# Will this change to a Trainium2 kernel pass its check?

The kernel runs 3 model parts in a row (amd135, samvit, qwen05) on the 8 cores of one Trainium2 chip. It is written with Tile and Bass and kept as a source tree under src/, which a build step joins into one file. The check builds it, runs it in the instruction-level simulator with the race detector on, and compares the outputs with a reference. The source before the change passes.

## The change

~~~diff
--- a/src/amd135/mlp.py
+++ b/src/amd135/mlp.py
@@ -47,7 +47,7 @@
 def act(k, r):
     t, s, a = k.t, k.s, k.act
     a.wait_ge(s.rs, 2 * r + 2)
-    a.wait_ge(s.hk, 8 * r)
+    a.wait_ge(s.hk, 8)
     for j in range(UNITS + 1):
         if j < UNITS:
             a.wait_ge(s.gu, 8 * r + 2 * j + 1)
--- a/src/common/arena.py
+++ b/src/common/arena.py
@@ -86,8 +86,8 @@
     ("yb", [7, 16], BF, "@pT+3904"),
     ("yo", [896], BF, "@pT+4160"),
     ("tabA", [384], F32, "@hidT"),
-    ("tabB", [512], F32, "@hidT+1536"),
-    ("tq", [1], F32, "@hidT+3584"),
+    ("tabB", [512], F32, "@mix"),
+    ("tq", [1], F32, "@mix+2048"),
     ("cs2", [2, 32], BF, None),
     ("knock", [16], BF, None),
     ("knocks", [8, 16], BF, None),
--- a/src/common/consts.py
+++ b/src/common/consts.py
@@ -96,7 +96,7 @@
         k.sp.dma_start(t.hank32[32 * a : 32 * a + 32], src).then_inc(s.lh, 16)
 def spread_bias(k):
     t, s = k.t, k.s
-    k.pool.wait_ge(s.kl, 12)
+    k.pool.wait_ge(s.kl, 6)
     k.pool.wait_ge(s.lh, 32)
     for a in range(2):
         for i in range(4):
--- a/src/schedule.py
+++ b/src/schedule.py
@@ -40,13 +40,13 @@
     consts.load_turns(k)
     stream.fill_all(k, 1, first[1:3], used[1:])
     consts.load_masks(k)
+    consts.load_bias(k)
     gather.fetch(k, 0)
     stream.fill_all(k, 3, first[3:], used[3:])
     stream.fill_all(k, LOADS, second[0:3], used[LOADS:])
     gather.fetch(k, 1)
     stream.fill_all(k, LOADS + 3, second[3:], used[LOADS + 3 :])
     consts.load_later(k)
-    consts.load_bias(k)
     n, loads = sam_config.FIRST_LOAD, list(sam_plan.loads(k))
     stream.fill_all(k, n, loads[0:3], used[n:])
     k.sp.wait_ge(s.pvd, 24)
@@ -76,7 +76,7 @@
             if r == 0:
                 consts.build_masks(k)
             gather.keys_and_values(k, r)
-            if r == 1:
+            if r == 0:
                 consts.spread_bias(k)
             attend.emit(k, r)
             weight = lambda c, r=r: stream.row(k, *plan.narrow(r, plan.WO + c), 768)
~~~

## Review

The change moves tabB and tq in the arena, lowers the kl wait, raises the hk wait of act in round 0 from 0 to 8 and moves the bias load and spread earlier. Which tensors lie at mix, hidT and nearby in src/common/arena.py?

~~~text
$ cat -n src/common/arena.py | sed -n '1,80p'
1	from concourse import mybir
2	from src.common.kinds import BF, F32, P
3	BYTES = {BF: 2, F32: 4}
4	RING, SLOT = 10, 6144
5	ROWS = [
6	    ("ring", [RING, SLOT], BF, None),
7	    ("kg", [8, 768], BF, None),
8	    ("vg", [8, 780], BF, None),
9	    ("kt", [6, 1024], BF, None),
10	    ("eye", [3, P], BF, None),
11	    ("mask", [8, 64], BF, None),
12	    ("maskw", [2, P], BF, None),
13	    ("vecs", [96], F32, None),
14	    ("brow", [768], BF, None),
15	    ("cs", [4, 32], F32, None),
16	    ("csr", [4, 32], F32, None),
17	    ("hank", [2, 6, 256], BF, None),
18	    ("turn", [5, P], BF, None),
19	    ("ones", [P], BF, None),
20	    ("ones32", [P], F32, None),
21	    ("mnew", [14], BF, None),
22	    ("tabT", [640], F32, None),
23	    ("vrow", [P], BF, None),
24	    ("gains", [76], BF, None),
25	    ("x", [768], F32, None),
26	    ("xb", [768], BF, None),
27	    ("hT", [6, P], BF, None),
28	    ("ra", [768], BF, None),
29	    ("rb", [768], BF, None),
30	    ("kr", [768], BF, None),
31	    ("qr", [768], BF, None),
32	    ("kT", [6, P], BF, None),
33	    ("vA", [12, 65], BF, None),
34	    ("qT", [6, P], BF, None),
35	    ("mE", [3, 66], BF, None),
36	    ("mL", [6], BF, None),
37	    ("mT", [3, P], BF, None),
38	    ("pT", [4, 2, 512], BF, None),
39	    ("rs4", [3, 4], F32, None),
40	    ("mix", [768], BF, None),
41	    ("mixT", [6, P], BF, None),
42	    ("sg", [2, 512], BF, "@pT"),
43	    ("hid", [2, 768], BF, "@pT+4096"),
44	    ("hidT", [24, P], BF, None),
45	    ("stat", [16], F32, None),
46	    ("lnst", [16], F32, None),
47	    ("hank32", [6, 352], BF, "@hidT"),
48	    ("hB", [6, P], BF, "@kr"),
49	    ("rB", [1], F32, None),
50	    ("pr", [768], F32, "@mix"),
51	    ("po", [768], F32, "@ra"),
52	    ("xs", [768], BF, "@qr"),
53	    ("kp", [2, 768], BF, "@kt"),
54	    ("vp", [2, 780], BF, "@kt+3072"),
55	    ("kn", [4, 1024], BF, "@kg"),
56	    ("kpos", [4, 8, P], BF, "@vg"),
57	    ("xq", [896], BF, "@kg+8192"),
58	    ("pgh", [8, 14], BF, "@kg+10240"),
59	    ("pgx", [8, 14], F32, "@kg+10496"),
60	    ("yq", [8, 112], F32, "@kt"),
61	    ("qx", [7, 2], F32, "@pT"),
62	    ("qa", [7, 2], F32, "@pT+64"),
63	    ("qs", [7, 2], F32, "@pT+128"),
64	    ("qm", [8], F32, "@pT+192"),
65	    ("qh", [7, 2], BF, "@pT+256"),
66	    ("qk", [9, 2], BF, "@pT+320"),
67	    ("qc", [30], F32, "@pT+384"),
68	    ("qg", [14, 2], BF, "@pT+512"),
69	    ("qn", [2], BF, "@pT+576"),
70	    ("vt", [P], BF, "@pT+640"),
71	    ("ma", [28], F32, "@pT+896"),
72	    ("mb", [28], F32, "@pT+1024"),
73	    ("mc", [28], BF, "@pT+1152"),
74	    ("nm", [1], F32, "@pT+1216"),
75	    ("d28", [28], BF, "@pT+1280"),
76	    ("qw", [2, 224], BF, "@pT+1344"),
77	    ("qwn", [2, 14], BF, "@pT+2240"),
78	    ("rq", [28], F32, "@pT+2304"),
79	    ("qo", [7, 2], BF, "@pT+2432"),
80	    ("ph", [7, 2], BF, "@pT+2496"),
~~~

The change moves load_bias and spread_bias in src/schedule.py. What is the order of the instruction streams on each engine there?

~~~text
$ cat -n src/schedule.py | sed -n '1,80p'
1	from concourse import mybir
2	from src.amd135 import attend, finish, gather, mlp, plan, qkv
3	from src.amd135.config import EPS, LAYERS, LOADS
4	from src.common import consts, halves, norm, out, pe, stream
5	from src.common.arena import RING
6	from src.common.kinds import BF, CORES, P
7	from src.qwen05 import begin, cache
8	from src.qwen05 import config as q_config
9	from src.qwen05 import finish as q_finish
10	from src.qwen05 import mix as q_mix
11	from src.qwen05 import mlp as q_mlp
12	from src.qwen05 import norm as q_norm
13	from src.qwen05 import out as q_out
14	from src.qwen05 import plan as q_plan
15	from src.qwen05 import qkv as q_qkv
16	from src.qwen05 import scores as q_scores
17	from src.samvit import attend as sam_attend
18	from src.samvit import config as sam_config
19	from src.samvit import finish as sam_finish
20	from src.samvit import mlp as sam_mlp
21	from src.samvit import plan as sam_plan
22	from src.samvit import qkv as sam_qkv
23	from src.samvit import swap
24	AMD135 = """ring kg vg kt eye mask maskw vecs cs csr x xb hT ra rb kr qr kT vA qT mE mL mT pT rs4 mix mixT sg hid hidT stat
25	xs brow hank turn mnew tabT vrow gains hank32 cs2 tq tabB kn hB rB pr po"""
26	SAMVIT = "ring eye vecs brow hank x xb hT kT vA qT mE mT pT rs4 mix mixT hid hidT stat lnst xs kp vp kn kpos xq hB pr po"
27	QWEN05 = """ring eye vecs turn ones ones32 mnew stat kpos xq pgh pgx yq qx qa qs qm qh qk qc qg qn vt ma mb mc nm d28 qw qwn rq qo
28	ph px sq hq yp ys yb yo"""
29	def first_meeting(k):
30	    t, nc = k.t, k.nc
31	    nc.gpsimd.memset(t.knock[:], 0.0)
32	    with k.tc.collective(replica_groups=[list(range(CORES))], shared_outs=[t.knocks[:]], sems=1) as cc:
33	        inc = cc.remote_dma_broadcast_einops(t.knocks[:], t.knock[:], remote_sem=cc.sems[0], repeat="R p f -> S p R f")
34	        cc.wait_inc(cc.sems[0], inc, acquire=[t.knocks[:]], block_collective=True)
35	def feed(k):
36	    s = k.s
37	    used = [None] * RING + plan.used(s, 0) + plan.used(s, 1)
38	    first, second = (list(plan.loads(k, r)) for r in range(LAYERS))
39	    stream.fill_all(k, 0, first[0:1], used)
40	    consts.load_turns(k)
41	    stream.fill_all(k, 1, first[1:3], used[1:])
42	    consts.load_masks(k)
43	    gather.fetch(k, 0)
44	    stream.fill_all(k, 3, first[3:], used[3:])
45	    stream.fill_all(k, LOADS, second[0:3], used[LOADS:])
46	    gather.fetch(k, 1)
47	    stream.fill_all(k, LOADS + 3, second[3:], used[LOADS + 3 :])
48	    consts.load_later(k)
49	    consts.load_bias(k)
50	    n, loads = sam_config.FIRST_LOAD, list(sam_plan.loads(k))
51	    stream.fill_all(k, n, loads[0:3], used[n:])
52	    k.sp.wait_ge(s.pvd, 24)
53	    cache.load(k)
54	def feed_more(k):
55	    s = k.s
56	    used, n, loads = plan.used(s, 0)[5:] + plan.used(s, 1) + sam_plan.used(s), sam_config.FIRST_LOAD, list(sam_plan.loads(k))
57	    k.sp.wait_ge(s.xa, 16)
58	    stream.fill_all(k, n + 3, loads[3:], used)
59	    k.sp.wait_ge(s.lpv, 16)
60	    stream.fill_all(k, q_config.FIRST_LOAD, q_plan.loads(k), used[3:])
61	def amd135(k):
62	    s = k.s
63	    shared = [d[:, :, :] for d in (*k.keys_all[0], *k.keys_all[1], *k.values_all)]
64	    tensors = k.used(AMD135) + shared
65	    with k.tc.tile_critical(done=k.ended(tensors, (s.ep, s.ea, s.ev, s.eg, s.es))):
66	        feed(k)
67	        for r in range(LAYERS):
68	            norm.rms(k, 2 * r, 2 * r, consts.gain(k, 6 * r), EPS)
69	            if r == 0:
70	                consts.build_turns(k)
71	                k.pe.wait_ge(s.ht, 2)
72	                pe.warm(k, 5, 8)
73	            qkv.products(k, r)
74	            qkv.turns(k, r)
75	            qkv.leave(k, r)
76	            if r == 0:
77	                consts.build_masks(k)
78	            gather.keys_and_values(k, r)
79	            if r == 1:
80	                consts.spread_bias(k)
~~~

The change lowers the kl wait in spread_bias. What do the loads in src/common/consts.py wait for and increment?

~~~text
$ cat -n src/common/consts.py | sed -n '1,80p'
1	import numpy as np
2	from concourse import bass
3	from src.common.kinds import ALU, BF, CORES, F32, NEG, P
4	GAINS = [
5	    ("samvit_g_a", 24, 6), ("samvit_b_a", 30, 6), ("samvit_g_m", 36, 6), ("samvit_b_m", 42, 6), ("qwen05_g_a", 60, 7),
6	    ("qwen05_g_m", 67, 7),
7	]
8	CHUNKED = [
9	    ("samvit_b_q", 48, 0, 6), ("samvit_b_k", 54, 6, 6), ("qwen05_b_q", 74, 12, 7), ("qwen05_b_k", 81, 19, 1),
10	    ("qwen05_b_v", 82, 20, 1),
11	]
12	TURNS, NROWS = 21, 23
13	NVEC = 85
14	BROWS = [("samvit_b_v", 0, 1), ("samvit_b_o", 1, 1), ("samvit_b_up", 2, 2), ("samvit_b_down", 4, 1)]
15	def token(i, core):
16	    return 128 * (i // 16) + 16 * core + i % 16
17	def tables(nc):
18	    p = np.arange(P)
19	    eye = np.eye(P, dtype=np.float32)
20	    stack = (p[:, None] % 64 == p[None, :]).astype(np.float32)
21	    a = nc.inline_tensor(np.concatenate([eye, stack, eye[::-1]], axis=1), name="tab_eye")
22	    keys = np.array([token(i, c) for c in range(CORES) for i in range(64)], np.float32)
23	    b = nc.inline_tensor(keys[None, :], name="tab_keys")
24	    e = p % 64
25	    turned, sign = (e + 32) % 64, np.where(e < 32, -1.0, 1.0)
26	    picks = [(e, 1.0), (64 + e, 1.0), (turned, sign), (64 + turned, sign), (p - e + turned, sign)]
27	    d = nc.inline_tensor(np.concatenate([(p[:, None] == q) * f for q, f in picks], axis=1).astype(np.float32), name="tab_turn")
28	    rows = np.array([[[token(i % 64, c)] for i in range(P)] for c in range(CORES)], np.float32)
29	    c = nc.inline_tensor(rows, name="tab_rows")
30	    return a, b, c, d
31	def load(k):
32	    nc, t, ins = k.nc, k.t, k.ins
33	    a, k.tab_keys, k.tab_rows, k.tab_turn = tables(nc)
34	    x = ins["amd135_x"][:, :].rearrange("(j r i) f -> r j i f", r=CORES, i=16)
35	    k.me = nc.sync.partition_id()
36	    nc.sync.dma_start(t.xb[:], x[k.me])
37	    nc.scalar.dma_start(t.tabA[:], a[:, :])
38	    for i, name in enumerate(("amd135_g_a", "amd135_g_m")):
39	        out = t.gains[:, 12 * i : 12 * i + 12].rearrange("p (l c) -> p l c", l=2)
40	        nc.scalar.dma_start(out, ins[name][:, :].rearrange("l (p c) -> p l c", c=6))
41	def build(k):
42	    nc, t = k.nc, k.t
43	    v = nc.vector
44	    v.tensor_copy(t.eye[:], t.tabA[:].rearrange("p (n f) -> p n f", n=3))
45	    v.tensor_copy(t.vecs[:, 0:24], t.gains[:, 0:24])
46	    v.tensor_copy(t.x[:], t.xb[:])
47	    nc.gpsimd.memset(t.stat[:, 15:16], -0.5)
48	    nc.gpsimd.memset(t.vA[:], 1.0)
49	    nc.gpsimd.memset(t.mE[:], 0.0)
50	    nc.gpsimd.memset(t.mT[:], 0.0)
51	    nc.gpsimd.memset(t.pT[:, 1], 0.0)
52	    nc.gpsimd.memset(t.ones[:], 1.0)
53	    nc.gpsimd.memset(t.ones32[:], 1.0)
54	    nc.gpsimd.memset(t.brow[:], 0.0)
55	def load_turns(k):
56	    t, s, ins = k.t, k.s, k.ins
57	    for j, name in enumerate(("amd135_cos", "amd135_sin")):
58	        turn = ins[name][:, :].rearrange("(j r i) f -> r j i f", r=CORES, i=16)
59	        k.sp.dma_start(t.cs2[:, j], turn[k.me]).then_inc(s.lt, 16)
60	def load_masks(k):
61	    t, s = k.t, k.s
62	    k.sp.dma_start(t.tq[:], k.tab_rows[k.me]).then_inc(s.lm, 16)
63	    k.sp.dma_start(t.tabB[:], k.tab_keys[:, :].broadcast_to([P, 512])).then_inc(s.lm, 16)
64	def build_turns(k):
65	    t, s, v = k.t, k.s, k.dve
66	    v.wait_ge(s.lt, 32)
67	    v.tensor_copy(t.cs[:, 0:2], t.cs2[:])
68	    v.tensor_scalar(t.cs[:, 2:4], t.cs2[:], 0.125, None, ALU.mult).then_inc(s.ct, 1)
69	    v.wait_ge(s.ct, 1)
70	def build_masks(k):
71	    t, s, v = k.t, k.s, k.dve
72	    v.wait_ge(s.lm, 32)
73	    v.tensor_scalar(t.mask[:], t.tabB[:].rearrange("p (r i) -> p r i", r=8), t.tq[:], NEG, ALU.is_gt, ALU.mult).then_inc(s.ct, 1)
74	    v.wait_ge(s.ct, 2)
75	    rows = t.mask[:, :, 0:32].rearrange("p r (u i) -> p u r i", u=2)
76	    v.tensor_copy(t.maskw[:].rearrange("p u (r i) -> p u r i", r=8), rows).then_inc(s.ct, 1)
77	    k.pe.wait_ge(s.ct, 3)
78	def load_later(k):
79	    t, s, ins, sp = k.t, k.s, k.ins, k.sp
80	    for name, col, n in GAINS:
~~~

The lines showed tabB now at mix, tq at mix+2048, pr also at mix, and hank32 over hidT together with tabA. Hazards: tabB/tq against mix, mixT and pr; hank32 against tabA and hidT; kl counts; a blocked SP queue. What do load_bias and spread_bias wait for?

~~~text
$ cat -n src/common/consts.py | sed -n '78,140p'
78	def load_later(k):
79	    t, s, ins, sp = k.t, k.s, k.ins, k.sp
80	    for name, col, n in GAINS:
81	        sp.dma_start(t.gains[:, col : col + n], ins[name][:].rearrange("(p c) -> p c", c=n)).then_inc(s.lc, 16)
82	    for name, _, row, n in CHUNKED:
83	        sp.dma_start(t.vrow[row : row + n, :], ins[name][:].rearrange("(n p) -> n p", p=P)).then_inc(s.lc, 16)
84	    for i, name in enumerate(("qwen05_cos", "qwen05_sin")):
85	        src = bass.AP(tensor=ins[name][:, :].tensor, offset=0, ap=[[32, 1], [0, 4], [1, 32]])
86	        dst = t.vrow[TURNS + i : TURNS + i + 1, :].rearrange("p (n e) -> p n e", n=4)
87	        sp.dma_start(dst, src).then_inc(s.lc, 16)
88	    sp.dma_start(t.tabT[:], k.tab_turn[:, :]).then_inc(s.lc, 16)
89	    for name, row, n in BROWS:
90	        sp.dma_start(t.brow[row : row + n, :], ins[name][:].rearrange("(n f) -> n f", f=768)).then_inc(s.lb, 16)
91	def load_bias(k):
92	    t, s = k.t, k.s
93	    bias = k.ins["samvit_pos_bias"][:, :]
94	    for a in range(2):
95	        src = bass.AP(tensor=bias.tensor, offset=2047 * a + 896 - 128 * (k.me % 2), ap=[[1, 32], [4094, 6], [1, 352]])
96	        k.sp.dma_start(t.hank32[32 * a : 32 * a + 32], src).then_inc(s.lh, 16)
97	def spread_bias(k):
98	    t, s = k.t, k.s
99	    k.pool.wait_ge(s.kl, 12)
100	    k.pool.wait_ge(s.lh, 32)
101	    for a in range(2):
102	        for i in range(4):
103	            out, src = t.hank[32 * i : 32 * i + 32, a], t.hank32[32 * a : 32 * a + 32, :, 32 * i : 32 * i + 256]
104	            k.pool.tensor_copy(out, src).then_inc(s.hk, 1)
105	            k.pool.wait_ge(s.hk, 4 * a + i + 1)
106	def build_later(k):
107	    t, s, v = k.t, k.s, k.dve
108	    k.pe.wait_ge(s.lc, 16 * 14)
109	    k.pe.wait_ge(s.ht, 8)
110	    columns = t.bank16(6)[:, 0:NROWS]
111	    k.pe.transpose(columns, t.vrow[0:NROWS, :], t.eye[0:NROWS, 0, 0:NROWS]).then_inc(s.lv2, 1)
112	    v.wait_ge(s.lv2, 1)
113	    v.tensor_scalar(t.vecs[:, 48:54], columns[:, 0:6], 0.125, None, ALU.mult)
114	    v.tensor_copy(t.vecs[:, 54:60], columns[:, 6:12])
115	    v.tensor_copy(t.vecs[:, 74:NVEC], columns[:, 12:NROWS]).then_inc(s.lv2, 1)
116	    v.tensor_copy(t.vecs[:, 24:48], t.gains[:, 24:48])
117	    v.tensor_copy(t.vecs[:, 60:74], t.gains[:, 60:74])
118	    v.tensor_copy(t.turn[:], t.tabT[:].rearrange("p (n f) -> p n f", n=5))
119	    own = t.eye[:, 1, 0:2].unsqueeze(1).broadcast_to([P, 7, 2])
120	    v.tensor_scalar(t.mnew[:].rearrange("p (g b) -> p g b", b=2), own, -NEG, NEG, ALU.mult, ALU.add)
121	    k.pe.wait_ge(s.lv2, 2)
122	def gain(k, col):
123	    return lambda c0, c1: k.t.vecs[:, col + c0 : col + c1].unsqueeze(2).broadcast_to([P, c1 - c0, P])
~~~

The layer loop began in lines 61 to 80 of src/schedule.py. What follows in the layer loop and after it?

~~~text
$ cat -n src/schedule.py | sed -n '78,157p'
78	            gather.keys_and_values(k, r)
79	            if r == 1:
80	                consts.spread_bias(k)
81	            attend.emit(k, r)
82	            weight = lambda c, r=r: stream.row(k, *plan.narrow(r, plan.WO + c), 768)
83	            out.product(k, r, 0, weight)
84	            out.turn(k, r, 1)
85	            out.turned(k, r, 1)
86	            out.product(k, r, 1, weight)
87	            out.residual(k, r)
88	            if r == 1:
89	                gather.release(k)
90	            norm.rms(k, 2 * r + 1, 2 * r + 1, consts.gain(k, 12 + 6 * r), EPS)
91	            halves.swap_rows(k, r, True)
92	            if r == 1:
93	                consts.build_later(k)
94	            mlp.emit(k, r)
95	            halves.send_part(k, r)
96	            halves.residual(k, r, k.t.xb[:] if r == LAYERS - 1 else k.t.x[:])
97	        finish.hand_over(k, 2 * LAYERS)
98	        for sem, n in ((s.lk, 48 * LAYERS), (s.lv, 16 * LAYERS), (s.crl, 16)):
99	            k.pool.wait_ge(sem, n)
100	        k.pool.wait_ge(s.lxa, 16)
101	        k.close((s.dn, 4), (s.po, 2), (s.x, 4))
102	def samvit(k):
103	    s = k.s
104	    tensors = k.used(SAMVIT) + [k.y0_all[:, :, :], k.y1_all[:, :, :]]
105	    with k.tc.tile_critical(done=k.ended(tensors, (s.ep, s.ea, s.ev, s.eg, s.es))):
106	        feed_more(k)
107	        sam_finish.begin(k)
108	        norm.layer(k, sam_config.NORM, 0, sam_config.X0, sam_config.G_A, sam_config.B_A, sam_config.EPS)
109	        sam_qkv.products(k)
110	        sam_qkv.leave(k)
111	        swap.keys_and_values(k)
112	        swap.send_input(k)
113	        cache.turn(k)
114	        sam_attend.emit(k)
115	        weight = lambda i: stream.row(k, *sam_plan.narrow(sam_plan.WO + i), 768)
116	        out.product(k, sam_config.ROUND, 0, weight, (sam_qkv.bias(k, sam_config.B_O), k.t.brow))
117	        out.turn(k, sam_config.ROUND, 1)
118	        out.turned(k, sam_config.ROUND, 1)
119	        out.product(k, sam_config.ROUND, 1, weight)
120	        out.residual(k, sam_config.ROUND)
121	        norm.layer(k, sam_config.NORM + 1, 1, sam_config.X0 + 1, sam_config.G_M, sam_config.B_M, sam_config.EPS)
122	        halves.swap_rows(k, sam_config.ROUND, False)
123	        sam_mlp.emit(k)
124	        halves.send_part(k, sam_config.ROUND)
125	        halves.residual(k, sam_config.ROUND, k.t.xb[:])
126	        sam_finish.hand_over(k)
127	        k.sp.wait_ge(s.y0a, 32)
128	        for sem, n in ((s.lpk, 16), (s.lpv, 16), (s.ly0, 4), (s.ly1, 4), (s.lhx, 26), (s.lpx, 48)):
129	            k.pool.wait_ge(sem, n)
130	        k.close((s.dn, 6), (s.po, 3), (s.x, 7))
131	def qwen05(k):
132	    t, s = k.t, k.s
133	    tensors = k.used(QWEN05)
134	    with k.tc.tile_critical(done=k.ended(tensors, (s.ep, s.ea, s.ev, s.eg, s.es))):
135	        begin.emit(k)
136	        q_norm.emit(k, t.qx[:], q_config.G_A, t.qh[:], 1, 1, 0)
137	        q_finish.clear(k)
138	        q_qkv.products(k)
139	        q_qkv.turns(k)
140	        q_scores.products(k)
141	        q_scores.maxima(k)
142	        q_scores.weights(k)
143	        q_mix.products(k)
144	        q_mix.leave(k)
145	        q_out.product(k)
146	        q_norm.emit(k, t.px[:], q_config.G_M, t.ph[:], 9, 19, 3)
147	        q_out.gather(k)
148	        q_mlp.products(k)
149	        q_mlp.gates(k)
150	        q_mlp.down(k)
151	        q_finish.emit(k)
152	        for sem, n in ((s.lpg, 32), (s.ly2, 4)):
153	            k.pool.wait_ge(sem, n)
154	        for arm in k.pool.switch_core_id(n=128):
155	            if arm.logical % 8 == 0:
156	                k.pool.wait_ge(s.lhq, 16)
157	        k.close((s.qp, 13), (s.qa, 3), (s.qd, 28))
~~~

The act function of src/amd135/mlp.py now waits for hk 8 in round 0 too. Which tensors do act and product write and read there?

~~~text
$ cat -n src/amd135/mlp.py | sed -n '1,80p'
1	from src.amd135.plan import down, gate, up
2	from src.common.kinds import ACT, ALU
3	from src.common.pe import flips, wide
4	from src.common.stream import row
5	UNITS = 4
6	def emit(k, r):
7	    for j in range(UNITS):
8	        gate_up(k, r, j)
9	        if j:
10	            turn(k, r, j - 1)
11	    turn(k, r, UNITS - 1)
12	    product(k, r, 1)
13	    product(k, r, 0)
14	    act(k, r)
15	    dve(k, r)
16	def gate_up(k, r, j):
17	    t, s, pe = k.t, k.s, k.pe
18	    if j >= 2:
19	        pe.wait_ge(s.hid, 4 * r + j - 1)
20	        pe.wait_ge(s.hx, 8 * r + 8)
21	    for side, place in enumerate((gate, up)):
22	        for c in range(6):
23	            n, at = place(r, c)
24	            if j == 0:
25	                if side == 0 and c % 3 == 0:
26	                    pe.wait_ge(s.ht, 4 * r + 3 + c // 3)
27	                if c == 0:
28	                    pe.wait_ge(s.ld[n % 10], 32 * (n // 10 + 1))
29	            rows = (t.hT, t.hB)[j // 2][:, c]
30	            last = pe.matmul(t.bank(2 * (j % 2) + side), rows, row(k, n, at + 512 * (j % 2), 512), start=c == 0, stop=c == 5)
31	        last.then_inc(s.gu, 1)
32	def turn(k, r, j):
33	    t, s = k.t, k.s
34	    k.pe.wait_ge(s.hid, 4 * r + j + 1)
35	    if j >= 2:
36	        k.pe.wait_ge(s.hT2, 4 * r + j - 1)
37	    flips(k.pe, t.bank16(6 + j % 2), t.hid[:, j % 2], 0, 4, t.eye[:, 0], 4).then_inc(s.th, 1)
38	def product(k, r, side):
39	    t, s, pe = k.t, k.s, k.pe
40	    pe.wait_ge(s.hT2, 4 * r + 4)
41	    for c in range(8):
42	        n, at = down(r, c)
43	        if side == 1 and c == 0:
44	            pe.wait_ge(s.ld[n % 10], 32 * (n // 10 + 1))
45	        last = wide(pe, t.pair(2 * side), t.hidT[:, 8 * side + c], row(k, n, at, 768), c == 0, c == 7)
46	    last.then_inc(s.dn, 1)
47	def act(k, r):
48	    t, s, a = k.t, k.s, k.act
49	    a.wait_ge(s.rs, 2 * r + 2)
50	    a.wait_ge(s.hk, 8 * r)
51	    for j in range(UNITS + 1):
52	        if j < UNITS:
53	            a.wait_ge(s.gu, 8 * r + 2 * j + 1)
54	            if 4 * r + j >= 2:
55	                a.wait_ge(s.hid, 4 * r + j - 1)
56	            if j == 2:
57	                a.wait_ge(s.rx, r + 1)
58	            over = (t.stat[:, 1:2], t.rB[:])[j // 2]
59	            a.activation(t.sg[:, j % 2], t.bank(2 * (j % 2)), ACT.Silu, scale=over).then_inc(s.sg, 1)
60	        if j:
61	            a.wait_ge(s.th, 4 * r + j)
62	            dst = t.hidT[:, 4 * j - 4 : 4 * j].rearrange("p c n -> p (c n)")
63	            a.copy(dst, t.bank16(6 + (j - 1) % 2)[:, 0:512]).then_inc(s.hT2, 1)
64	def dve(k, r):
65	    t, s, v = k.t, k.s, k.dve
66	    for j in range(UNITS):
67	        v.wait_ge(s.gu, 8 * r + 2 * j + 2)
68	        v.wait_ge(s.sg, 4 * r + j + 1)
69	        if 4 * r + j >= 2:
70	            v.wait_ge(s.th, 4 * r + j - 1)
71	        up_, over = t.bank(2 * (j % 2) + 1), (t.stat[:, 1:2], t.rB[:])[j // 2]
72	        v.scalar_tensor_tensor(t.hid[:, j % 2, 0:512], up_, over, t.sg[:, j % 2], ALU.mult, ALU.mult).then_inc(s.hid, 1)
~~~

Several tensors share bytes at hidT and mix. Which lines of src name hidT, hank32, tabA, tabB, tq, mix, mixT, pr or hank?

~~~text
$ grep -rnE 't\.(hidT|hank32|hank|tabA|tabB|tq|mix|mixT|pr)\b' src
src/samvit/mlp.py:48:        last = wide(pe, pair, t.hidT[:, 12 * side + c], row(k, n, at, 768), side == 1 and c == 0, c == 11)
src/samvit/mlp.py:61:        dst = t.hidT[:, 6 * j : 6 * j + 6].rearrange("p c n -> p (c n)")
src/samvit/attend.py:14:        add(k.pe, banks[a], t.eye[:, 2], t.hank[:, a, 2 * g : 2 * g + 2], stop=True).then_inc(s.mx, 1)
src/samvit/attend.py:46:                key_bias = t.hank[:, a, 2 * g + hd, 128 * u : 128 * u + 128]
src/common/halves.py:17:    sends.to_neighbour(k, [(t.pr[:], t.po[:], s.px, 16)], s.lpx)
src/common/halves.py:24:    v.tensor_tensor(out, t.x[:], t.pr[:], ALU.add).then_inc(s.x, 1)
src/common/consts.py:37:    nc.scalar.dma_start(t.tabA[:], a[:, :])
src/common/consts.py:44:    v.tensor_copy(t.eye[:], t.tabA[:].rearrange("p (n f) -> p n f", n=3))
src/common/consts.py:62:    k.sp.dma_start(t.tq[:], k.tab_rows[k.me]).then_inc(s.lm, 16)
src/common/consts.py:63:    k.sp.dma_start(t.tabB[:], k.tab_keys[:, :].broadcast_to([P, 512])).then_inc(s.lm, 16)
src/common/consts.py:73:    v.tensor_scalar(t.mask[:], t.tabB[:].rearrange("p (r i) -> p r i", r=8), t.tq[:], NEG, ALU.is_gt, ALU.mult).then_inc(s.ct, 1)
src/common/consts.py:96:        k.sp.dma_start(t.hank32[32 * a : 32 * a + 32], src).then_inc(s.lh, 16)
src/common/consts.py:103:            out, src = t.hank[32 * i : 32 * i + 32, a], t.hank32[32 * a : 32 * a + 32, :, 32 * i : 32 * i + 256]
src/common/softmax.py:45:    out = t.mix[:, 256 * g : 256 * g + 256].rearrange("p (h e) -> p h e", e=64)
src/common/out.py:9:    flips(k.pe, t.bank16(2), t.mix, first, count, t.eye[:, 0]).then_inc(s.tm, 1)
src/common/out.py:14:    dst = t.mixT[:, first : first + count].rearrange("p c n -> p (c n)")
src/common/out.py:23:        last = wide(k.pe, t.pair(0), t.mixT[:, c], weight(c), c == 0 and bias is None, c == 5)
src/amd135/mlp.py:45:        last = wide(pe, t.pair(2 * side), t.hidT[:, 8 * side + c], row(k, n, at, 768), c == 0, c == 7)
src/amd135/mlp.py:62:            dst = t.hidT[:, 4 * j - 4 : 4 * j].rearrange("p c n -> p (c n)")
~~~

The kl wait in spread_bias drops from 12 to 6. What does gather issue on SP and Pool, and what do these steps wait for?

~~~text
$ cat -n src/amd135/gather.py | sed -n '1,60p'
1	from src.amd135.config import LAYERS, PAIRS
2	from src.amd135.qkv import PIECES
3	from src.common import exchange
4	from src.common.kinds import BF, P
5	def buffers(k):
6	    shared = lambda name, shape: k.nc.dram_tensor(name, shape, BF, addr_space="Shared")
7	    k.keys_all = [[shared(f"keys{r}{g}", [P, 8, 256]) for g in range(PIECES)] for r in range(LAYERS)]
8	    k.values_all = [shared(f"values{r}", [P, 8, 780]) for r in range(LAYERS)]
9	def keys_and_values(k, r):
10	    t, s = k.t, k.s
11	    for g in range(PIECES):
12	        k.pool.wait_ge(s.kt, 3 * r + g + 1)
13	        piece = t.kT[:, 2 * g : 2 * g + 2].rearrange("p c n -> p (c n)")
14	        exchange.gather(k, k.keys_all[r][g][:, :, :], piece, s.ka[r][g], s.lk)
15	    k.pool.wait_ge(s.va, r + 1)
16	    exchange.gather_rows(k, k.values_all[r][:, :, :], t.vA[:].rearrange("p h e -> p (h e)"), (s.vr0, s.vr1)[r], s.lv)
17	    in_order(k, r)
18	def fetch(k, r):
19	    t, s, sp = k.t, k.s, k.sp
20	    if r:
21	        sp.wait_ge(s.pvd, 12 * r)
22	        sp.wait_ge(s.kl, 6 * r)
23	    for g in range(PIECES):
24	        sp.wait_ge(s.ka[r][g], exchange.SHARED)
25	        sp.dma_start(t.kg[:, :, 256 * g : 256 * g + 256], k.keys_all[r][g][:, :, :]).then_inc(s.kf[r][g], 16)
26	    sp.wait_ge((s.vr0, s.vr1)[r], exchange.SHARED)
27	    sp.dma_start(t.vg[:], k.values_all[r][:, :, :]).then_inc(s.vf, 16)
28	def in_order(k, r):
29	    t, s = k.t, k.s
30	    src = t.kg[:].rearrange("p r (h b i) -> p h b r i", h=PAIRS, b=8)
31	    for hp in range(PAIRS):
32	        if hp % 2 == 0:
33	            k.pool.wait_ge(s.kf[r][hp // 2], 16)
34	        out = t.kt[:, hp].rearrange("p (b r i) -> p b r i", b=8, r=8)
35	        k.pool.tensor_copy(out, src[:, hp]).then_inc(s.kl, 1)
36	def release(k):
37	    s = k.s
38	    k.pool.wait_ge(s.pvd, 12 * LAYERS)
39	    exchange.give_credits(k, s.crd, s.crl)
~~~

pr lies at mix with 3072 bytes. When does the neighbour write pr, and what orders that write after the tabB and tq reads in build_masks?

~~~text
$ cat -n src/common/halves.py | sed -n '1,40p'
1	from src.common import sends
2	from src.common.kinds import ALU
3	def swap_rows(k, i, rms):
4	    t, s = k.t, k.s
5	    flat = lambda ap: ap[:].rearrange("p c n -> p (c n)")
6	    jobs = [(flat(t.hB), flat(t.hT), s.hx, 8)]
7	    if rms:
8	        k.pool.wait_ge(s.rs, 2 * i + 2)
9	        jobs.append((t.rB[:], t.stat[:, 1:2], s.rx, 1))
10	    k.pool.wait_ge(s.ht, 4 * i + 4)
11	    sends.to_neighbour(k, jobs, s.lhx)
12	def send_part(k, i):
13	    t, s = k.t, k.s
14	    k.act.wait_ge(s.dn, 2 * i + 1)
15	    k.act.copy(t.po[:], t.pair(2)[:, 0:768]).then_inc(s.po, 1)
16	    k.pool.wait_ge(s.po, i + 1)
17	    sends.to_neighbour(k, [(t.pr[:], t.po[:], s.px, 16)], s.lpx)
18	def residual(k, i, out):
19	    t, s, v = k.t, k.s, k.dve
20	    v.wait_ge(s.dn, 2 * i + 2)
21	    v.tensor_tensor(t.x[:], t.x[:], t.pair(0)[:, 0:768], ALU.add).then_inc(s.xr, 1)
22	    v.wait_ge(s.xr, i + 1)
23	    v.wait_ge(s.px, 16 * i + 16)
24	    v.tensor_tensor(out, t.x[:], t.pr[:], ALU.add).then_inc(s.x, 1)
~~~

Line 45 of src/common/softmax.py takes a view of mix. Which engine writes it, and after what?

~~~text
$ cat -n src/common/softmax.py | sed -n '1,60p'
1	from src.common.kinds import ACT, ALU, P, X
2	from src.common.pe import add
3	RING = 3
4	KEPT = 4
5	def open_unit(k, n):
6	    if n >= RING:
7	        k.pe.wait_ge(k.s.mxf, n - RING + 1)
8	    return k.t.bank(n % RING)
9	def row_maxima(k, n, out, per=1):
10	    k.dve.wait_ge(k.s.mx, n + 1)
11	    src = k.t.bank(n % RING).rearrange("p (h c) -> p h c", h=per)
12	    k.dve.tensor_reduce(out, src, X, ALU.max, negate=True).then_inc(k.s.mxf, 1)
13	def column(t, g, a, hd, count):
14	    at = 64 * a + hd
15	    return t.mE[:, g, at : at + count]
16	def flip_maxima(k, bank, g, n):
17	    eye = k.t.eye[:].rearrange("p n f -> p (n f)")[:, 0:128]
18	    for at in range(0, n, 128):
19	        width = min(128, n - at)
20	        last = add(k.pe, bank[0:66, at : at + width], k.t.mE[:, g], eye[:, 0:width], start=at == 0, stop=True)
21	    return last
22	def add_maxima(k, out, a, r, mT, n, copies):
23	    half = slice(64 * a, 64 * a + 64)
24	    one = k.t.eye[half, 1, r : r + 1].broadcast_to([64, P])
25	    rows = mT[half].unsqueeze(1).broadcast_to([64, copies, n])
26	    add(k.pe, out.rearrange("p (u n) -> p u n", u=copies), one, rows)
27	def weights(k, m, n, at=0):
28	    t, s = k.t, k.s
29	    k.act.wait_ge(s.st, m + 1)
30	    if m >= KEPT:
31	        k.act.wait_ge(s.pvd, m - KEPT + 1)
32	    src = t.pair(2 + m % 2)[:].rearrange("p (a n) -> p a n", a=2)[:, :, 0 : 4 * n].rearrange("p a (h n) -> p a h n", n=n)
33	    out = t.pT[:, m % KEPT, :, 0 : 4 * (n + at)].rearrange("p a (h n) -> p a h n", n=n + at)[:, :, :, at:]
34	    k.act.activation(out, src, ACT.Exp).then_inc(s.ex, 1)
35	def open_columns(k, m):
36	    if m >= 2:
37	        k.pe.wait_ge(k.s.ex, m - 1)
38	    return k.t.pair(2 + m % 2)
39	def mixed(k, gi, g, done):
40	    t, s = k.t, k.s
41	    k.dve.wait_ge(s.pvd, done)
42	    src = t.bank(3)[:, 0:260].rearrange("p (h e) -> p h e", e=65)
43	    k.dve.reciprocal(t.rs4[:, g].unsqueeze(2), src[:, :, 64:65]).then_inc(s.rv, 1)
44	    k.dve.wait_ge(s.rv, gi + 1)
45	    out = t.mix[:, 256 * g : 256 * g + 256].rearrange("p (h e) -> p h e", e=64)
46	    over = t.rs4[:, g].unsqueeze(2).broadcast_to([P, 4, 64])
47	    k.dve.tensor_tensor(out, src[:, :, 0:64], over, ALU.mult).then_inc(s.mi, 1)
~~~

The source showed the critical sections with done tensors. What do the docs say about the entry of tile_critical and about tensors that share bytes?

~~~text
$ grep -rnE 'tile_critical|critical section|alloc_sbuf_tensor_at' docs
(library or docs, not printed)
~~~

The grep of docs pointed to lines 118 to 170 of docs/trainium-docs/programming-models/02-tile.md. Which engines wait at the entry of a critical section with done, and for which accesses: can the SP load into hank32 start before DVE has read tabA?

~~~text
$ cat -n docs/trainium-docs/programming-models/02-tile.md | sed -n '116,172p'
(library or docs, not printed)
~~~

Lines 153 to 154 of the Tile page showed that, for a section with done=, accesses to alias tensors are ordered at its edges, which covers tabA against hank32.

## Verdict

1. The change moves tabB and tq from hidT to mix, issues both hank32 loads before gather.fetch(0), spreads the bias in round 0 with kl 6, and lets ACT wait for hk 8 in both rounds.
2. tabB now overlaps mix, mixT and pr; tq, at mix+2048 and so past the 1536 bytes of mix, overlaps mixT and pr. DVE waits lm 32 and reads them (consts.py 72-73), then waits ct 2 (line 74). softmax.py 47 writes mix and out.turned (out.py 14-15) writes mixT later on DVE. The neighbour writes pr in send_part, after hx from a swap that waits ht 4i+4 (halves.py 10), set by DVE after the masks.
3. hank32 overlaps tabA, which DVE reads in consts.build. The Tile page says of a section with done= that accesses to tensors which alloc_sbuf_tensor_at put on shared bytes under different names are ordered at its edges as if to one tensor, so the load waits for that read. tabB no longer lies under hank32.
4. hidT in round 0 now lands on live hank32. Pool waits lh 32, copies and adds 8 to hk; act waits hk 8 (mlp.py 50) before its hidT copies.
5. kl 6 is met by the six Pool copies of in_order(0). cache.load follows pvd 24.
6. Deadlock: the loads stand on SP ahead of fetch(0); spread_bias precedes swap_rows on Pool and waits for nothing later. It weighed most with step 4, and both close.

Forecast: passes.

## The check

~~~text
tile_stack_amd135_samvit_qwen05.py: 43 modules, 1685 lines
Relative error of output 0 in the simulator: 5.981e-03
Relative error of output 1 in the simulator: 7.603e-03
Relative error of output 2 in the simulator: 8.294e-03
1 passed
~~~

## What the pass rests on

The check passed, as the answer said. act now waits hk 8 in round 0 and send_part in the same round has Pool wait po 1, which ACT sets after act. Does moving spread_bias alone back to round 1 leave ACT and Pool waiting on each other?

The round 0 place of spread_bias on Pool guards two things: hank32 is read before ACT overwrites hidT in the round 0 MLP, and the hk 8 that act awaits (mlp.py 50) is reached in that round. With the spread back in round 1, ACT should stop at hk 8 in round 0. Its po increment in send_part (halves.py 15) never comes, so Pool stays at po 1 (halves.py 16) and does not reach spread_bias, the one incrementer of hk.

~~~diff
--- a/src/schedule.py
+++ b/src/schedule.py
@@ -76,7 +76,7 @@
             if r == 0:
                 consts.build_masks(k)
             gather.keys_and_values(k, r)
-            if r == 0:
+            if r == 1:
                 consts.spread_bias(k)
             attend.emit(k, r)
             weight = lambda c, r=r: stream.row(k, *plan.narrow(r, plan.WO + c), 768)
~~~

Deadlock, likely in the run and with semaphore names: ACT waits for hk to reach 8, Pool waits for po to reach 1, and PE and DVE stall behind the missing sg increments of round 0.

~~~text
tile_stack_amd135_samvit_qwen05.py: 43 modules, 1685 lines
E   concourse.bass_interp.DeadlockException: Deadlock detected!
Core 6 deadlocked waiting for Sem161 (hk), sem=0 is_ge 8 in I-1511
Core 6 deadlocked waiting for Sem145 (po), sem=0 is_ge 1 in I-1548
Core 6 deadlocked waiting for Sem190 (ka10), sem=0 is_ge 32 in I-242
Core 6 deadlocked waiting for Sem135 (sg), sem=0 is_ge 1 in I-1531
Core 6 deadlocked waiting for Sem136 (hid), sem=0 is_ge 1 in I-1425
(cores stuck: [0, 1, 2, 3, 4, 5, 6, 7]; every core's waits and its program are in check.log)
1 failed
~~~

## Why

In the version that passed, Pool runs spread_bias (src/common/consts.py) in round 0 ahead of send_part, and its eight copies out of hank32 bring hk to 8, for which act (src/amd135/mlp.py, line 50) waits before ACT writes hidT over the same bytes. With the spread alone moved back to round 1, the run deadlocked: hk stood at 0 against 8 and po at 0 against 1. That bears out the place of the spread. No run drops the hk wait, so its part in guarding hank32 is not isolated, nor is the move of tabB and tq. In these sources, the kernel passed where Pool reached spread_bias before the send_part of the first round whose act waits for hk 8, and hung where the spread came after it.

Read before the verdict: src/common/arena.py:1-80, src/schedule.py:1-80, src/common/consts.py:1-80, src/common/consts.py:78-140, src/schedule.py:78-157, src/amd135/mlp.py:1-80, src/amd135/gather.py:1-60, src/common/halves.py:1-40, src/common/softmax.py:1-60, docs/trainium-docs/programming-models/02-tile.md:116-172.
